# Will this change to a Trainium2 kernel pass its check?

The kernel runs 3 model parts in a row (pe, gru, lumina) on the 8 cores of one Trainium2 chip. It is written with Tile and Bass and kept as a source tree under src/, which a build step joins into one file. The check builds it, runs it in the instruction-level simulator with the race detector on, and compares the outputs with a reference. The source before the change passes.

## The change

~~~diff
--- a/src/lumina/mod.py
+++ b/src/lumina/mod.py
@@ -4,19 +4,20 @@
 from src.lumina import config as c
 AF = mybir.ActivationFunctionType
 ALU = mybir.AluOpType
-def product(nc, a, t, k, s, stream, tk):
-    pe = nc.tensor
-    stream.need(pe, tk["cond"])
-    s.ct.up(pe.transpose(a.bank_bf(2, 12), t["lvrow"][:, :], k.ident[0:12, 0:12]))
-    s.cs.wait(pe, 1)
-    for ch in range(c.K):
-        stream.need(pe, tk["w_mod"][ch // 4])
+def turn_cond(nc, a, t, k, s, stream, tk):
+    stream.need(nc.tensor, tk["cond"])
+    s.ct.up(nc.tensor.transpose(a.bank_bf(6, 12), t["lvrow"][:, :], k.ident[0:12, 0:12]))
+def product(nc, a, t, s, stream, tk, chunks):
+    s.cs.wait(nc.tensor, 1)
+    for ch in chunks:
+        stream.need(nc.tensor, tk["w_mod"][ch // 4])
         for n in range(3):
-            last = pe.matmul(a.bank(7, c.W, rows=slice(32 * n, 32 * n + 1)), lhsT=t["condb"][:, ch : ch + 1], rhs=t["w_mod"][:, ch, c.W * n : c.W * n + c.W], start=ch == 0, stop=ch == c.K - 1)
-    s.md.up(last)
+            last = nc.tensor.matmul(a.bank(7, c.W, rows=slice(32 * n, 32 * n + 1)), lhsT=t["condb"][:, ch : ch + 1], rhs=t["w_mod"][:, ch, c.W * n : c.W * n + c.W], start=ch == 0, stop=ch == c.K - 1)
+    if ch == c.K - 1:
+        s.md.up(last)
 def silu(nc, a, t, s):
     s.ct.wait(nc.scalar, 1)
-    s.cs.up(nc.scalar.activation(t["condb"][:, :], a.bank_bf(2, 12), AF.Silu))
+    s.cs.up(nc.scalar.activation(t["condb"][:, :], a.bank_bf(6, 12), AF.Silu))
 def add_bias(nc, a, t, s, stream, tk):
     s.md.wait(nc.vector, 1)
     for n in range(3):
--- a/src/pe/attention.py
+++ b/src/pe/attention.py
@@ -17,7 +17,6 @@
     if n == 0:
         s.ro.wait(nc.tensor, 12)
         s.nq.wait(nc.tensor, 3)
-        s.fr.wait(nc.tensor, 6)
         s.ht.wait(nc.tensor, 10)
     if n == 1:
         s.t1.wait(nc.tensor, 6)
--- a/src/pe/back.py
+++ b/src/pe/back.py
@@ -4,22 +4,23 @@
 from src.pe import ln_m, load, proj
 def section(tc, a, t, k, ins, stream, tk):
     nc = tc.nc
-    s = Sems(tc, "pb", own="h2 mv fin", pe="vt ct md pj fm tr", act="vec cs", dve="xa st ag fi fo hr", pool="gm bb pp px ve rs xm")
+    s = Sems(tc, "pb", own="h2 mv fin", pe="vt ct md pj fm tr", act="vec cs", dve="xa st ag fi fo hr", pool="gm bb ve rs xm")
     done = {}
     a.used.clear()
     with tc.tile_critical(name="pe_back", done=done):
         ln_m.vectors(nc, a, t, k, s, stream, tk)
-        mod.product(nc, a, t, k, s, stream, tk)
         proj.project(nc, a, t, s, "g")
         proj.project(nc, a, t, s, "e")
+        mod.turn_cond(nc, a, t, k, s, stream, tk)
+        mod.product(nc, a, t, s, stream, tk, range(6))
         ln_m.transpose(nc, a, t, k, s, "g")
         ln_m.fold_mix(nc, a, t, k, s)
+        mod.product(nc, a, t, s, stream, tk, range(6, 12))
         ln_m.transpose(nc, a, t, k, s, "e")
         ln_m.store_vectors(nc, a, t, s)
         mod.silu(nc, a, t, s)
         for own in "ge":
             ln_m.store(nc, a, t, s, nc.scalar, own)
-        mod.add_bias(nc, a, t, s, stream, tk)
         for n in range(2):
             proj.add(nc, a, t, s, "g", n)
             ln_m.stats(nc, t, s, "g", n)
@@ -32,7 +33,7 @@
         ln_m.store(nc, a, t, s, nc.vector, "g")
         ln_m.normalize(nc, t, s, "e")
         ln_m.store(nc, a, t, s, nc.vector, "e")
-        proj.prepare(nc, t, s, stream, tk)
+        mod.add_bias(nc, a, t, s, stream, tk)
         ln_m.prepare(nc, t, s)
         for own in "ge":
             ln_m.rstd(nc, t, k, s, own)
@@ -45,5 +46,5 @@
         tk |= l_load.projections(nc, t, ins, stream)
         s.gm.wait(nc.sync, 1)
         s.bb.wait(nc.sync, 2)
-        close(nc, a, s, done, "dve act pe pool", [(s.mv, ["modv"]), (s.h2, ["h2T", 0, 3])])
+        close(nc, a, s, done, "dve act pe pool", [(s.mv, ["modv", 3]), (s.h2, ["h2T", 0])])
 
--- a/src/pe/front.py
+++ b/src/pe/front.py
@@ -16,7 +16,7 @@
 def section(tc, a, t, k, ins, stream):
     nc = tc.nc
     s = Sems(tc, "pf", own="ws fin", pe="bm tr ct pj rt nr pv st2 po fl", act="be ht cd cs qb nq vv ex",
-             dve="vec st ag hr t1 qc ro sq nk kb cl fm rc nd", pool="ve rs fr wo")
+             dve="vec st ag hr t1 qc ro sq nk kb cl fm rc nd", pool="ve rs wo pp px")
     done = {}
     a.used.clear()
     with tc.tile_critical(name="pe_front", done=done):
@@ -25,7 +25,6 @@
         tk |= load.second(nc, t, ins, stream, tk)
         for i in range(c.TILES):
             ln_a.rstd(nc, t, k, s, i)
-        qkv.frame(nc, t, s)
         for op, i in steps(PE):
             if op == "T":
                 ln_a.transpose(nc, a, t, k, s, i)
@@ -85,6 +84,7 @@
         tk["w_down"] = load.down(nc, t, ins, stream, 1)
         tk |= l_load.modulation(nc, t, ins, stream)
         proj.fold_scale(nc, t, s, stream, tk)
+        proj.prepare(nc, t, s, stream, tk)
         close(nc, a, s, done, "dve act pe pool")
     return tk
 
--- a/src/pe/ln_m.py
+++ b/src/pe/ln_m.py
@@ -79,7 +79,6 @@
             for f in range(2):
                 scale(nc, t, s, eng, 4 * f + j, t["h2T"][:, 4 * f + j, 96:160], a.bank_bf(3 - j // 2, 64, at=128 * (j % 2) + 64 * f))
 def prepare(nc, t, s):
-    s.px.wait(nc.gpsimd, 2)
     for own in "ge":
         s.bb.up(nc.gpsimd.tensor_tensor(out=t["bb_" + own][:, :], in0=bc(t, own, 2), in1=bc(t, own, 3), op=ALU.mult))
 def residual(nc, t, s):
--- a/src/pe/load.py
+++ b/src/pe/load.py
@@ -22,9 +22,9 @@
 def own_rows(nc, t, ins, pid):
     g = ins["pe_x"][c.FIRST :, :].rearrange("(t s) d -> t s d", t=c.STEPS)
     for s in range(c.STEPS):
-        nc.sync.dma_start(out=t["xo_g"][16 * s : 16 * s + 16, :], in_=g[s, bass.ds(pid * 16, 16), :])
+        nc.scalar.dma_start(out=t["xo_g"][16 * s : 16 * s + 16, :], in_=g[s, bass.ds(pid * 16, 16), :])
     for n in range(2):
-        nc.sync.dma_start(out=t["xo_e"][64 * n : 64 * n + 64, :], in_=ins["pe_x"][bass.ds(pid * 64, 64), 512 * n : 512 * n + 512])
+        nc.scalar.dma_start(out=t["xo_e"][64 * n : 64 * n + 64, :], in_=ins["pe_x"][bass.ds(pid * 64, 64), 512 * n : 512 * n + 512])
 def second(nc, t, ins, stream, tk):
     k = {}
     for ticket in tk["w"] + tk["cs"] + tk["gb"] + tk["bqk"] + [tk["bv"]]:
--- a/src/pe/mlp.py
+++ b/src/pe/mlp.py
@@ -4,7 +4,7 @@
 AF = mybir.ActivationFunctionType
 ALU = mybir.AluOpType
 M = c.HIDDEN // 128
-UP_BANKS = (6, 7, 0, 1)
+UP_BANKS = (0, 1, 6, 7)
 LATE = 16
 ORDER = tuple(range(LATE, M)) + tuple(range(LATE))
 def up(nc, a, t, s, stream, tk, m):
--- a/src/pe/out.py
+++ b/src/pe/out.py
@@ -6,7 +6,7 @@
     return [(buf[:, :], t["y_g"][:, :], "R (t i) f -> S (t R i) f", {"t": 6})]
 def sends_e(t, buf):
     return [(buf[:, :], t["y_e"][:, :], "R (n m) f -> S (R m) (n f)", {"n": 2})]
-def store(nc, bufs, out):
-    return (nc.sync.dma_start(out=out[c.FIRST :, :], in_=bufs[0][:, :]),
-            nc.sync.dma_start(out=out[0 : c.FIRST, :], in_=bufs[1][:, :]))
+def store(nc, bufs, out, here):
+    return (nc.sync.dma_start(out=out[c.FIRST :, :], in_=bufs[0][:, :], cond=here),
+            nc.sync.dma_start(out=out[0 : c.FIRST, :], in_=bufs[1][:, :], cond=here))
 
--- a/src/pe/plan.py
+++ b/src/pe/plan.py
@@ -35,6 +35,8 @@
     "V": ("D", 14336, (128, 10, 192), BF),
     "bvrow": ("D", 18176, (1, 128), BF),
     "bvraw": ("D", 18432, (1, 128), BF),
+    "tmp_g": ("D", 4096, (96, 1024), F32),
+    "tmp_e": ("D", 25600, (128, 512), F32),
     "sq0": ("D", 25600, (128, 512), BF),
     "sq1": ("D", 26624, (128, 512), BF),
     "rope_tmp": ("D", 32768, (128, 2, 512), BF),
--- a/src/pe/proj.py
+++ b/src/pe/proj.py
@@ -6,17 +6,17 @@
     return t["bc_" + own][0 : OWN[own], j, :]
 def fold_scale(nc, t, s, stream, tk):
     s.ro.wait(nc.gpsimd, 12)
-    s.fr.wait(nc.gpsimd, 6)
     stream.need(nc.gpsimd, tk["bc"][0])
     for ch in range(c.K):
         stream.need(nc.gpsimd, tk["w_o"][ch // 4])
         s.wo.up(nc.gpsimd.tensor_tensor(out=t["w_o"][:, ch, :], in0=t["w_o"][:, ch, :], in1=t["bc_g"][:, 0, :], op=ALU.mult))
 def prepare(nc, t, s, stream, tk):
     pool = nc.gpsimd
+    s.nr.wait(pool, 6)
     for ticket in tk["bc"] + tk["bc_e"]:
         stream.need(pool, ticket)
     for own in "ge":
-        tmp, xb = t["bb_" + own][:, :], t["xb_" + own][:, :]
+        tmp, xb = t["tmp_" + own][:, :], t["xb_" + own][:, :]
         s.pp.up(pool.tensor_tensor(out=tmp, in0=bc(t, own, 0), in1=bc(t, own, 1), op=ALU.mult))
         s.pp.wait(pool, s.pp.count())
         s.px.up(pool.tensor_tensor(out=xb, in0=t["xo_" + own][:, :], in1=tmp, op=ALU.add))
@@ -33,7 +33,6 @@
         s.pj.up(last)
 def add(nc, a, t, s, own, n=0):
     s.pj.wait(nc.vector, n + 1 if own == "g" else 3)
-    s.px.wait(nc.vector, 1 if own == "g" else 2)
     rows, cols = slice(0, OWN[own]), slice(512 * n, 512 * n + 512)
     xb = t["xb_" + own][:, cols]
     s.xa.up(nc.vector.tensor_tensor(out=xb, in0=a.bank(n if own == "g" else 2, rows=rows), in1=xb, op=ALU.add))
--- a/src/pe/qkv.py
+++ b/src/pe/qkv.py
@@ -6,12 +6,11 @@
 def unit(m):
     at, n = c.GROUPS[m // 2]
     return (0 if m % 2 else 1), at, n, ("QA", "QB") if m % 2 else ("KA", "KB")
-def frame(nc, t, s):
-    s.rs.wait(nc.gpsimd, c.TILES)
-    jobs = [(name, slice(half, half + 64), 0.0) for name, half in (("QA", 64), ("QB", 0), ("KA", 64), ("KB", 0))]
-    for name, rows, value in jobs + [("KA", slice(64, 65), 1.0), ("KB", slice(0, 1), 1.0)]:
-        s.fr.wait(nc.gpsimd, s.fr.count())
-        s.fr.up(nc.gpsimd.memset(t[name][rows, :], value))
+def frame(nc, t):
+    for name, half in (("QA", 64), ("QB", 0), ("KA", 64), ("KB", 0)):
+        nc.vector.memset(t[name][half : half + 64, :], 0.0)
+    for name, row in (("KA", 64), ("KB", 0)):
+        nc.vector.memset(t[name][row : row + 1, :], 1.0)
 def duplicate(nc, t, s, stream, tk, j):
     for ticket in tk["cs"][3 * j : 3 * j + 3]:
         stream.need(nc.scalar, ticket)
@@ -88,7 +87,6 @@
         s.nk.up(nc.vector.tensor_reduce(out=t["ksm"][:, m // 2 : m // 2 + 1], in_=a.bank(2 + m % 2, n), axis=mybir.AxisListType.X, op=ALU.max))
     else:
         s.nr.wait(nc.scalar, m + 1)
-        s.fr.wait(nc.scalar, 6)
         for h, name in enumerate(names):
             row = slice(64 - 64 * h, 65 - 64 * h)
             last = nc.scalar.activation(t[name][row, at : at + n], a.bank(2 + m % 2, n, rows=row), AF.Copy, scale=-c.HEAD / 2 * MARGIN)
--- a/src/schedule.py
+++ b/src/schedule.py
@@ -9,7 +9,7 @@
 from src.lumina import out as l_out
 from src.lumina.plan import EARLY as LUMINA_EARLY
 from src.lumina.plan import PLAN as LUMINA_PLAN
-from src.pe import attention_true_max, back, front, load, mlp_section
+from src.pe import attention_true_max, back, front, load, mlp_section, qkv
 from src.pe import out as pe_out
 from src.pe.plan import PLAN as PE_PLAN
 def run(tc, ins, outs):
@@ -21,15 +21,16 @@
     a.place(LUMINA_EARLY)
     a.place(GRU_PLAN)
     a.place(LUMINA_PLAN)
+    load.own_rows(nc, t, ins, nc.scalar.partition_id())
     nc.vector.memset(t["ones"][:, :], 1.0)
     nc.vector.memset(t["V"][:, :, 64:128], 1.0)
     k.early(nc)
+    qkv.frame(nc, t)
     stream = Stream(tc)
     def before_mix():
         tk = front.section(tc, a, t, k, ins, stream)
         tc.no_sync_barrier()
         attention_true_max.again(tc, a, t, k)
-        load.own_rows(nc, t, ins, pid)
         k.late(nc)
         return tk
     tk = exchange.scatter(tc, [(t["recv_g"][:, :, :], t["send_g"][:, :, :]), (t["recv_e"][:, :, :], t["send_e"][:, :, :])], body=before_mix)
@@ -45,7 +46,7 @@
     exchange.scatter(tc, [(t["lrecv"][:, :, :, :], t["lsend"][:, :, :, :])], "R p n S i -> S p n R i")
     sections.project(tc, a, t, k, stream, tk)
     arrived = exchange.gather(tc, t["lh2_all"][:, :, :, :], t["lh2_own"][:, :, :], "R p q i -> S p R q i")
-    for store in (*pe_out.store(nc, y0, outs[0]), nc.sync.dma_start(out=outs[1][:, :], in_=y1[:, :])):
+    for store in (*pe_out.store(nc, y0, outs[0], pid == 0), nc.sync.dma_start(out=outs[1][:, :], in_=y1[:, :], cond=pid == 0)):
         order.behind(tc, store, arrived, "output stores run beside lumina's MLP, not beside its exchanges")
     sections.feed_forward(tc, a, t, k, stream, tk)
     exchange.scatter(tc, [(t["lpr"][:, u, :], t[f"lps{u}"][:, :]) for u in range(2)], "R (S i) f -> S (R i) f")
~~~

## Review

The diff adds tmp_g and tmp_e, moves the residual preparation into the front section and drops several waits. The question is where the tiles xo_g, xo_e, xb_g, xb_e, tmp_g, QA, KA, modv and w_mod lie in src/pe/plan.py, and which tiles share their bytes.

~~~text
$ cat -n src/pe/plan.py | sed -n '1,80p'
1	from src.common.arena import BF, F32, I32
2	PLAN = {
3	    "x": ("A", 0, (128, 10, 1024), BF),
4	    "hT": ("A", 20480, (128, 8, 1280), BF),
5	    "wraw": ("A", 40960, (128, 3, 8, 128), BF),
6	    "wqkv": ("A", 47104, (128, 3, 8, 128), BF),
7	    "hrow0": ("A", 53248, (128, 1024), BF),
8	    "hrow1": ("A", 55296, (128, 1024), BF),
9	    "hrow2": ("D", 30720, (128, 1024), BF),
10	    "qk0": ("A", 57344, (128, 2, 1280), BF),
11	    "csrow": ("A", 62464, (128, 2, 10, 32), BF),
12	    "w_down": ("A", 0, (128, 32, 1024), BF),
13	    "w_up0": ("B", 0, (128, 8, 2048), BF),
14	    "w_up1": ("B", 32768, (128, 8, 2048), BF),
15	    "w_o": ("C", 0, (128, 8, 1024), BF),
16	    "csdup": ("D", 19456, (128, 2, 10, 128), BF),
17	    "vec": ("D", 3136, (128, 48), F32),
18	    "gain": ("D", 3328, (128, 8), F32),
19	    "bqk": ("D", 3872, (128, 2), BF),
20	    "gb_a": ("D", 3424, (128, 2, 8), BF),
21	    "mv": ("D", 3456, (128, 16, 2), F32),
22	    "rs": ("D", 3584, (128, 16), F32),
23	    "beff": ("D", 3648, (128, 4), F32),
24	    "raw": ("D", 3680, (128, 2, 12), F32),
25	    "ksm": ("D", 3776, (128, 8), F32),
26	    "fm": ("D", 3808, (128, 8), F32),
27	    "flag": ("D", 3840, (1, 1), I32),
28	    "fmx": ("D", 2912, (128, 2, 3), F32),
29	    "cosT": ("D", 4096, (128, 1280), BF),
30	    "sinT": ("D", 6656, (128, 1280), BF),
31	    "QA": ("D", 9216, (128, 1280), BF),
32	    "QB": ("D", 11776, (128, 1280), BF),
33	    "KA": ("D", 28160, (128, 1280), BF),
34	    "KB": ("D", 61440, (128, 1280), BF),
35	    "V": ("D", 14336, (128, 10, 192), BF),
36	    "bvrow": ("D", 18176, (1, 128), BF),
37	    "bvraw": ("D", 18432, (1, 128), BF),
38	    "sq0": ("D", 25600, (128, 512), BF),
39	    "sq1": ("D", 26624, (128, 512), BF),
40	    "rope_tmp": ("D", 32768, (128, 2, 512), BF),
41	    "PT": ("D", 19456, (128, 3, 1024), BF),
42	    "nmx": ("D", 27648, (128, 10, 2), BF),
43	    "rc": ("D", 30720, (128, 2, 256), F32),
44	    "cl": ("D", 32768, (128, 2, 256), F32),
45	    "send_g": ("D", 34816, (128, 8, 96), BF),
46	    "send_e": ("D", 36352, (128, 8, 64), BF),
47	    "recv_g": ("D", 37376, (128, 8, 96), BF),
48	    "recv_e": ("D", 38912, (128, 8, 64), BF),
49	    "xo_g": ("D", 39936, (96, 1024), BF),
50	    "xo_e": ("D", 41984, (128, 512), BF),
51	    "bc_g": ("D", 43008, (128, 4, 1024), BF),
52	    "bc_e": ("D", 51200, (128, 4, 512), BF),
53	    "xb_g": ("D", 55296, (96, 1024), F32),
54	    "xb_e": ("D", 59392, (128, 512), F32),
55	    "h2T": ("D", 61440, (128, 8, 160), BF),
56	    "ones": ("D", 64000, (128, 128), BF),
57	    "vrow": ("D", 64256, (48, 128), BF),
58	    "hid": ("D", 4096, (128, 32, 160), BF),
59	    "bb_g": ("D", 19456, (96, 1024), F32),
60	    "bb_e": ("D", 23552, (128, 512), F32),
61	    "h2_g": ("D", 25600, (96, 1024), BF),
62	    "h2_e": ("D", 27648, (128, 512), BF),
63	    "y_g": ("D", 28672, (96, 1024), BF),
64	    "y_e": ("D", 30720, (128, 512), BF),
65	}
~~~

Lines 29 to 61 show tmp_g would cover cosT and part of sinT from 4096, tmp_e would cover sq0 and sq1 from 25600, and KB shares 61440 with h2T. They did not place modv or w_mod. The diff edits run in src/schedule.py: in what order do sections, placements, partition reads and k.early stand there?

~~~text
$ cat -n src/schedule.py | sed -n '1,60p'
1	from src.common import exchange, order
2	from src.common.arena import BF, Arena
3	from src.common.consts import Consts
4	from src.common.stream import Stream
5	from src.gru import out as gru_out
6	from src.gru import section as gru_section
7	from src.gru.plan import PLAN as GRU_PLAN
8	from src.lumina import mod, sections
9	from src.lumina import out as l_out
10	from src.lumina.plan import EARLY as LUMINA_EARLY
11	from src.lumina.plan import PLAN as LUMINA_PLAN
12	from src.pe import attention_true_max, back, front, load, mlp_section
13	from src.pe import out as pe_out
14	from src.pe.plan import PLAN as PE_PLAN
15	def run(tc, ins, outs):
16	    nc = tc.nc
17	    pid = nc.sync.partition_id()
18	    a = Arena(nc)
19	    k = Consts(tc, a)
20	    t = a.place(PE_PLAN)
21	    a.place(LUMINA_EARLY)
22	    a.place(GRU_PLAN)
23	    a.place(LUMINA_PLAN)
24	    nc.vector.memset(t["ones"][:, :], 1.0)
25	    nc.vector.memset(t["V"][:, :, 64:128], 1.0)
26	    k.early(nc)
27	    stream = Stream(tc)
28	    def before_mix():
29	        tk = front.section(tc, a, t, k, ins, stream)
30	        tc.no_sync_barrier()
31	        attention_true_max.again(tc, a, t, k)
32	        load.own_rows(nc, t, ins, pid)
33	        k.late(nc)
34	        return tk
35	    tk = exchange.scatter(tc, [(t["recv_g"][:, :, :], t["send_g"][:, :, :]), (t["recv_e"][:, :, :], t["send_e"][:, :, :])], body=before_mix)
36	    back.section(tc, a, t, k, ins, stream, tk)
37	    every = mod.gather(tc, t)
38	    mlp_section.section(tc, a, t, k, ins, stream, tk, every)
39	    y0, y1 = pe_out.buffers(nc), gru_out.buffer(nc)
40	    exchange.publish(tc, pe_out.sends_g(t, y0[0]), [y0[0][:, :]])
41	    exchange.gather(tc, t["hn_all"][:, :, :, :], t["hn_own"][:, :, :], "R p q i -> S p R q i", hold=True,
42	                    body=lambda: gru_section.section(tc, a, t, k, ins, stream, tk, every))
43	    exchange.publish(tc, pe_out.sends_e(t, y0[1]) + gru_out.sends(t, y1), [y0[1][:, :], y1[:, :]])
44	    sections.attend(tc, a, t, k, stream, tk)
45	    exchange.scatter(tc, [(t["lrecv"][:, :, :, :], t["lsend"][:, :, :, :])], "R p n S i -> S p n R i")
46	    sections.project(tc, a, t, k, stream, tk)
47	    arrived = exchange.gather(tc, t["lh2_all"][:, :, :, :], t["lh2_own"][:, :, :], "R p q i -> S p R q i")
48	    for store in (*pe_out.store(nc, y0, outs[0]), nc.sync.dma_start(out=outs[1][:, :], in_=y1[:, :])):
49	        order.behind(tc, store, arrived, "output stores run beside lumina's MLP, not beside its exchanges")
50	    sections.feed_forward(tc, a, t, k, stream, tk)
51	    exchange.scatter(tc, [(t["lpr"][:, u, :], t[f"lps{u}"][:, :]) for u in range(2)], "R (S i) f -> S (R i) f")
52	    sections.finish(tc, a, t, k)
53	    l_out.send(tc, t)
54	    l_out.store(nc, t, outs[2])
~~~

The plan lines did not show any semaphore. The diff drops the semaphore fr from front, adds pp and px there, and moves the preparation in beside fold_scale. The question is what stands before proj.prepare on each engine in src/pe/front.py.

~~~text
$ cat -n src/pe/front.py | sed -n '1,80p'
1	from src.common.sems import Sems, close
2	from src.common.warm import warm
3	from src.lumina import load as l_load
4	from src.pe import attention, ln_a, load, proj, qkv
5	from src.pe import config as c
6	PE = """H12 T0 H3 T1 H2 B K0 T2 Q0 V0 T3 V1 x0 y0 T4 c0 c1 c2 T5 K1 c3 c4 c5 Q1 T6 k0 q0 T7 k1 V2 x1 T8 q1 y1 V3 T9
7	        K2 V4 k2 Q2 x2 q2 y2"""
8	ACT = "T0 W T1 B K0 T2 Q0 D0 V0 T3 V1 D1 T4 c0 c1 c2 y0 T5 K1 c3 c4 c5 Q1 T6 T7 V2 T8 y1 V3 T9 K2 V4 Q2 y2"
9	DVE = """S0 G0 S1 N0 G1 S2 N1 A W G2 S3 N2 G3 S4 N3 G4 x0 y0 S5 N4 G5 X0 S6 N5 G6 S7 N6 G7 S8 N7 G8 S9 N8 G9 x1 y1
10	         k0 q0 N9 X1 k1 q1 x2 k2 X2 Z y2 q2"""
11	UNIT = {"K": lambda g: 2 * g, "Q": lambda g: 2 * g + 1}
12	NORM = {"x": "K", "y": "Q"}
13	def steps(order):
14	    for step in order.split():
15	        yield step[0], int(step[1:] or 0)
16	def section(tc, a, t, k, ins, stream):
17	    nc = tc.nc
18	    s = Sems(tc, "pf", own="ws fin", pe="bm tr ct pj rt nr pv st2 po fl", act="be ht cd cs qb nq vv ex",
19	             dve="vec st ag hr t1 qc ro sq nk kb cl fm rc nd", pool="ve rs fr wo")
20	    done = {}
21	    a.used.clear()
22	    with tc.tile_critical(name="pe_front", done=done):
23	        tk = load.first(nc, t, ins, stream)
24	        nc.scalar.preload_act_table_set("natural_log_exp_and_others")
25	        tk |= load.second(nc, t, ins, stream, tk)
26	        for i in range(c.TILES):
27	            ln_a.rstd(nc, t, k, s, i)
28	        qkv.frame(nc, t, s)
29	        for op, i in steps(PE):
30	            if op == "T":
31	                ln_a.transpose(nc, a, t, k, s, i)
32	            elif op == "B":
33	                ln_a.biases(nc, a, t, s, stream, tk)
34	            elif op == "H":
35	                warm(nc, a, t, i, 7)
36	            elif op in "xy":
37	                qkv.norms(nc, a, t, k, s, UNIT[NORM[op]](i))
38	            elif op == "c":
39	                qkv.table_block(nc, a, t, k, s, i)
40	            elif op == "V":
41	                qkv.values(nc, a, t, s, i)
42	            elif op in "KQ":
43	                qkv.project(nc, a, t, s, UNIT[op](i))
44	            else:
45	                qkv.rotate(nc, a, t, k, s, UNIT[op.upper()](i))
46	        for op, i in steps(ACT):
47	            if op == "D":
48	                qkv.duplicate(nc, t, s, stream, tk, i)
49	            elif op == "W":
50	                ln_a.scale_weights(nc, t, s, stream, tk, nc.scalar, range(3))
51	            elif op == "T":
52	                ln_a.evacuate(nc, a, t, s, i)
53	            elif op == "B":
54	                ln_a.store_biases(nc, a, t, s, stream, tk)
55	            elif op == "c":
56	                qkv.store_block(nc, a, t, s, i)
57	            elif op == "V":
58	                qkv.store_values(nc, a, t, s, i)
59	            elif op == "y":
60	                qkv.store_norms(nc, a, t, s, 2 * i + 1)
61	            else:
62	                qkv.add_bias(nc, a, t, s, UNIT[op](i))
63	        for op, i in steps(DVE):
64	            if op == "S":
65	                ln_a.stats(nc, t, s, stream, tk, i)
66	            elif op == "G":
67	                ln_a.aggregate(nc, t, s, i)
68	            elif op == "N":
69	                ln_a.normalize(nc, t, s, i)
70	            elif op in "xy":
71	                qkv.square(nc, t, s, UNIT[NORM[op]](i))
72	            elif op == "X":
73	                qkv.store_norms(nc, a, t, s, 2 * i)
74	            elif op == "Z":
75	                qkv.key_bound(nc, t, s)
76	            elif op == "A":
77	                ln_a.gain(nc, t, s, stream, tk)
78	            elif op == "W":
79	                ln_a.scale_weights(nc, t, s, stream, tk, nc.vector, range(3, 8))
80	            else:
~~~

The listing of src/pe/front.py stops at line 80. The diff rewrites src/pe/back.py, including its close call with modv 3 and h2T 0. The question is what stands on each engine around add_bias, and which engine passes which semaphore at the end.

~~~text
$ cat -n src/pe/back.py | sed -n '1,52p'
1	from src.common.sems import Sems, close
2	from src.lumina import load as l_load
3	from src.lumina import mod
4	from src.pe import ln_m, load, proj
5	def section(tc, a, t, k, ins, stream, tk):
6	    nc = tc.nc
7	    s = Sems(tc, "pb", own="h2 mv fin", pe="vt ct md pj fm tr", act="vec cs", dve="xa st ag fi fo hr", pool="gm bb pp px ve rs xm")
8	    done = {}
9	    a.used.clear()
10	    with tc.tile_critical(name="pe_back", done=done):
11	        ln_m.vectors(nc, a, t, k, s, stream, tk)
12	        mod.product(nc, a, t, k, s, stream, tk)
13	        proj.project(nc, a, t, s, "g")
14	        proj.project(nc, a, t, s, "e")
15	        ln_m.transpose(nc, a, t, k, s, "g")
16	        ln_m.fold_mix(nc, a, t, k, s)
17	        ln_m.transpose(nc, a, t, k, s, "e")
18	        ln_m.store_vectors(nc, a, t, s)
19	        mod.silu(nc, a, t, s)
20	        for own in "ge":
21	            ln_m.store(nc, a, t, s, nc.scalar, own)
22	        mod.add_bias(nc, a, t, s, stream, tk)
23	        for n in range(2):
24	            proj.add(nc, a, t, s, "g", n)
25	            ln_m.stats(nc, t, s, "g", n)
26	        ln_m.aggregate(nc, t, s, "g")
27	        proj.add(nc, a, t, s, "e")
28	        ln_m.stats(nc, t, s, "e")
29	        ln_m.aggregate(nc, t, s, "e")
30	        ln_m.normalize(nc, t, s, "g")
31	        ln_m.fold_out(nc, a, t, s)
32	        ln_m.store(nc, a, t, s, nc.vector, "g")
33	        ln_m.normalize(nc, t, s, "e")
34	        ln_m.store(nc, a, t, s, nc.vector, "e")
35	        proj.prepare(nc, t, s, stream, tk)
36	        ln_m.prepare(nc, t, s)
37	        for own in "ge":
38	            ln_m.rstd(nc, t, k, s, own)
39	        s.pj.wait(nc.gpsimd, 3)
40	        s.gm.up(nc.gpsimd.memset(t["gh0"][:, :], 0.0))
41	        ln_m.residual(nc, t, s)
42	        s.md.wait(nc.sync, 1)
43	        tk["w_down"] = load.down(nc, t, ins, stream, 0) + tk["w_down"]
44	        s.pj.wait(nc.sync, 3)
45	        tk |= l_load.projections(nc, t, ins, stream)
46	        s.gm.wait(nc.sync, 1)
47	        s.bb.wait(nc.sync, 2)
48	        close(nc, a, s, done, "dve act pe pool", [(s.mv, ["modv"]), (s.h2, ["h2T", 0, 3])])
~~~

The call close in the diff of src/pe/back.py now takes modv with 3 and h2T with 0 in one list. Sems is imported from src.common.sems by src/pe/front.py line 1. The question is what those lists mean, and whether the numbers name tiles, engines or banks that the semaphores release.

~~~text
$ cat -n src/common/sems.py | sed -n '1,60p'
1	ENGINES = {"pe": "tensor", "act": "scalar", "dve": "vector", "pool": "gpsimd"}
2	class Sem:
3	    def __init__(self, tc, name):
4	        self.sem = tc.alloc_semaphore(name)
5	        self.n = self.base = 0
6	        self.seen = {}
7	    def rebase(self):
8	        self.base = self.n
9	        return self
10	    def count(self):
11	        return self.n - self.base
12	    def up(self, inst, by=1):
13	        inst.then_inc(self.sem, by)
14	        self.n += by
15	        return self.count()
16	    def wait(self, engine, value):
17	        key = str(engine.engine)
18	        value += self.base
19	        if value > self.base and value > self.seen.get(key, 0):
20	            engine.wait_ge(self.sem, value)
21	            self.seen[key] = value
22	class Sems:
23	    banks = {}
24	    def __init__(self, tc, section, own="", **by_engine):
25	        for name in own.split():
26	            setattr(self, name, Sem(tc, f"{section}_{name}"))
27	        for engine, names in by_engine.items():
28	            bank = self.banks.setdefault((id(tc), engine), [])
29	            for i, name in enumerate(names.split()):
30	                if i == len(bank):
31	                    bank.append(Sem(tc, f"{engine}_{i}"))
32	                assert not hasattr(self, name), name
33	                setattr(self, name, bank[i].rebase())
34	def close(nc, a, s, done, engines, early=(), dram=()):
35	    for sem, names in early:
36	        done[(sem.sem, sem.n)] = a.whole(*names)
37	    for e in engines.split():
38	        s.fin.up(getattr(nc, ENGINES[e]).drain(fusable=True))
39	    done[(s.fin.sem, s.fin.n)] = a.touched(*[n for _, names in early for n in names]) + list(dram)
~~~

The diff splits product in src/lumina/mod.py, moves the transpose from bank 2 to bank 6 and accumulates in bank 7. The question is which rows, banks and waits add_bias and silu use there, and what mod.gather reads afterwards.

~~~text
$ cat -n src/lumina/mod.py | sed -n '1,50p'
1	from concourse import mybir
2	from src.common import exchange
3	from src.common.arena import F32
4	from src.lumina import config as c
5	AF = mybir.ActivationFunctionType
6	ALU = mybir.AluOpType
7	def product(nc, a, t, k, s, stream, tk):
8	    pe = nc.tensor
9	    stream.need(pe, tk["cond"])
10	    s.ct.up(pe.transpose(a.bank_bf(2, 12), t["lvrow"][:, :], k.ident[0:12, 0:12]))
11	    s.cs.wait(pe, 1)
12	    for ch in range(c.K):
13	        stream.need(pe, tk["w_mod"][ch // 4])
14	        for n in range(3):
15	            last = pe.matmul(a.bank(7, c.W, rows=slice(32 * n, 32 * n + 1)), lhsT=t["condb"][:, ch : ch + 1], rhs=t["w_mod"][:, ch, c.W * n : c.W * n + c.W], start=ch == 0, stop=ch == c.K - 1)
16	    s.md.up(last)
17	def silu(nc, a, t, s):
18	    s.ct.wait(nc.scalar, 1)
19	    s.cs.up(nc.scalar.activation(t["condb"][:, :], a.bank_bf(2, 12), AF.Silu))
20	def add_bias(nc, a, t, s, stream, tk):
21	    s.md.wait(nc.vector, 1)
22	    for n in range(3):
23	        row = slice(32 * n, 32 * n + 1)
24	        stream.need(nc.vector, tk["b_mod"][n])
25	        s.mv.up(nc.vector.tensor_tensor(out=t["modv"][row, :], in0=a.bank(7, c.W, rows=row), in1=t["bmod"][row, :], op=ALU.add))
26	def gather(tc, t):
27	    every = tc.nc.dram_tensor("mod_all", [8, 3, c.W], F32)
28	    exchange.gather(tc, every[:, :, :], t["modv"][0:65:32, :], "R p f -> S R p f")
29	    return every[:, :, :]
30	def columns(nc, a, t, k, s, stream, ticket):
31	    stream.need(nc.tensor, ticket)
32	    s.mt.up(nc.tensor.transpose(a.bank(5, 72), t["modrow"][:, :], k.ident32[0:72, 0:72]))
33	def store_columns(nc, a, t, s):
34	    s.mt.wait(nc.vector, 1)
35	    ps = a.bank(5, 72)
36	    nc.vector.tensor_copy(t["modT"][:, :], ps)
37	    nc.vector.tensor_copy(t["modb"][:, :], ps)
38	    s.mc.up(nc.vector.tensor_scalar(t["scaleT"][:, :], ps, 1.0, None, ALU.add))
~~~

In src/lumina/mod.py add_bias reads bank 7 rows after md. In src/common/sems.py close, lines 35 to 36, map a semaphore's final count to the listed names. The number 3 moves from h2 to mv in the close call of src/pe/back.py, line 48 before the change. Which engines read bank 3 in src/pe/ln_m.py, do they precede add_bias, and which banks do vectors and fold_mix use?

~~~text
$ cat -n src/pe/ln_m.py | sed -n '6,85p'
6	ALU = mybir.AluOpType
7	SLOT = {"g": 10, "e": 11}
8	def vectors(nc, a, t, k, s, stream, tk):
9	    for ticket in tk["vec"]:
10	        stream.need(nc.tensor, ticket)
11	    s.vt.up(nc.tensor.transpose(a.bank_bf(3, 48, at=64), t["vrow"][:, :], k.ident[0:48, 0:48]))
12	def store_vectors(nc, a, t, s):
13	    s.vt.wait(nc.scalar, 1)
14	    s.vec.up(nc.scalar.copy(t["vec"][:, :], a.bank_bf(3, 48, at=64)))
15	def mv(t, own):
16	    return t["mv"][0 : OWN[own], SLOT[own], :]
17	def rs(t, own):
18	    return t["rs"][0 : OWN[own], SLOT[own] : SLOT[own] + 1]
19	def stats(nc, t, s, own, n=0):
20	    s.xa.wait(nc.vector, n + 1 if own == "g" else 3)
21	    raw = t["raw"][0 : OWN[own], SLOT[own] - 10, 6 * n : 6 * n + 6]
22	    s.st.up(nc.vector.bn_stats(out=raw, in_=t["xb_" + own][:, 512 * n : 512 * n + 512]))
23	def aggregate(nc, t, s, own):
24	    parts = 2 if own == "g" else 1
25	    s.st.wait(nc.vector, 2 if own == "g" else 3)
26	    s.ag.up(nc.vector.bn_aggr(out=mv(t, own), in_=t["raw"][0 : OWN[own], SLOT[own] - 10, 0 : 6 * parts]))
27	    if own == "e":
28	        s.ag.wait(nc.vector, 2)
29	        s.fi.up(norm.fold_in(nc, mv(t, "e")))
30	def fold_mix(nc, a, t, k, s):
31	    s.fi.wait(nc.tensor, 1)
32	    s.fm.up(norm.fold_mix(nc, a.bank(3, 2), k.mix2, mv(t, "e")))
33	def fold_out(nc, a, t, s):
34	    s.fm.wait(nc.vector, 1)
35	    s.fo.up(nc.vector.tensor_copy(mv(t, "e"), a.bank(3, 2)))
36	    s.fo.wait(nc.vector, 1)
37	    s.fo.up(norm.fold_out(nc, mv(t, "e")))
38	def rstd(nc, t, k, s, own):
39	    if own == "g":
40	        s.ag.wait(nc.gpsimd, 1)
41	    else:
42	        s.fo.wait(nc.gpsimd, 2)
43	    s.rs.up(norm.rstd(nc, mv(t, own)[:, 1:2], rs(t, own), k.mhalf[0 : OWN[own], 0:1], c.EPS, s.ve, 1.0 if own == "g" else -1.0))
44	def normalize(nc, t, s, own):
45	    s.rs.wait(nc.vector, 1 if own == "g" else 2)
46	    s.hr.up(norm.normalize(nc, t["h2_" + own][:, :], t["xb_" + own][:, :], mv(t, own)[:, 0:1], rs(t, own)))
47	def transpose(nc, a, t, k, s, own):
48	    h = t["h2_" + own]
49	    if own == "g":
50	        s.hr.wait(nc.tensor, 1)
51	        for ch in range(c.K):
52	            ps = a.bank_bf(4 + ch // 5, 96, at=128 * (ch % 5))
53	            last = nc.tensor.transpose(ps, h[:, 128 * ch : 128 * ch + 128], k.ident[0:96, 0:96])
54	            if ch in (4, 7):
55	                s.tr.up(last)
56	    else:
57	        s.hr.wait(nc.tensor, 2)
58	        s.fo.wait(nc.tensor, 1)
59	        for j in range(4):
60	            last = nc.tensor.transpose(a.bank_bf(3 - j // 2, 128, at=128 * (j % 2)), h[:, 128 * j : 128 * j + 128], k.ident)
61	            if j % 2:
62	                s.tr.up(last)
63	def scale(nc, t, s, eng, ch, out, ps):
64	    g, b = t["vec"][:, ch : ch + 1], t["vec"][:, 8 + ch : 9 + ch]
65	    if eng is nc.scalar:
66	        s.h2.up(eng.activation(out, ps, AF.Identity, bias=b, scale=g))
67	    else:
68	        s.h2.up(eng.tensor_scalar(out, ps, g, b, ALU.mult, ALU.add))
69	def store(nc, a, t, s, eng, own):
70	    on_act = eng is nc.scalar
71	    s.vec.wait(eng, 1)
72	    if own == "g":
73	        s.tr.wait(eng, 2 if on_act else 1)
74	        for ch in range(5, 8) if on_act else range(5):
75	            scale(nc, t, s, eng, ch, t["h2T"][:, ch, 0:96], a.bank_bf(4 + ch // 5, 96, at=128 * (ch % 5)))
76	    else:
77	        s.tr.wait(eng, 4 if on_act else 3)
78	        for j in range(2, 4) if on_act else range(2):
79	            for f in range(2):
80	                scale(nc, t, s, eng, 4 * f + j, t["h2T"][:, 4 * f + j, 96:160], a.bank_bf(3 - j // 2, 64, at=128 * (j % 2) + 64 * f))
81	def prepare(nc, t, s):
82	    s.px.wait(nc.gpsimd, 2)
83	    for own in "ge":
84	        s.bb.up(nc.gpsimd.tensor_tensor(out=t["bb_" + own][:, :], in0=bc(t, own, 2), in1=bc(t, own, 3), op=ALU.mult))
85	def residual(nc, t, s):
~~~

Lines 12 to 14, 33 to 35 and 77 to 80 answer it: the vector engine reads bank 3 in fold_out and store e, both ahead of add_bias in the new order, and the scalar engine reads it in store_vectors, which raises vec, and bank 2 in store e. The diff reorders UP_BANKS in src/pe/mlp.py. Which banks, waits and bank users stand there, and does any pairing depend on that order?

~~~text
$ cat -n src/pe/mlp.py | sed -n '1,75p'
1	from concourse import mybir
2	from src.pe import config as c
3	from src.pe.proj import OWN, bc
4	AF = mybir.ActivationFunctionType
5	ALU = mybir.AluOpType
6	M = c.HIDDEN // 128
7	UP_BANKS = (6, 7, 0, 1)
8	LATE = 16
9	ORDER = tuple(range(LATE, M)) + tuple(range(LATE))
10	def up(nc, a, t, s, stream, tk, m):
11	    pe = nc.tensor
12	    half, at = m // 16, 128 * (m % 16)
13	    if m % 16 == 0:
14	        for ticket in tk["w_up", half]:
15	            stream.need(pe, ticket)
16	    s.ge.wait(pe, m - 3)
17	    ps = a.bank(UP_BANKS[m % 4], 160)
18	    for ch in range(c.K):
19	        last = pe.matmul(ps, lhsT=t[f"w_up{half}"][:, ch, at : at + 128], rhs=t["h2T"][:, ch, :], start=ch == 0, stop=ch == c.K - 1)
20	    s.up.up(last)
21	def gelu(nc, a, t, s, m):
22	    s.up.wait(nc.scalar, m + 1)
23	    s.ge.up(nc.scalar.activation(t["hid"][:, m, :], a.bank(UP_BANKS[m % 4], 160), AF.Gelu_apprx_tanh, bias=t["vec"][:, 16 + m : 17 + m]))
24	def down_g(nc, a, t, s, stream, tk, n):
25	    for i, m in enumerate(ORDER):
26	        s.ge.wait(nc.tensor, m + 1)
27	        stream.need(nc.tensor, tk["w_down"][m // 4])
28	        last = nc.tensor.matmul(a.bank(2 + n, rows=slice(0, 96)), lhsT=t["hid"][:, m, 0:96], rhs=t["w_down"][:, m, 512 * n : 512 * n + 512], start=i == 0, stop=i == M - 1)
29	    s.dn.up(last)
30	def down_e(nc, a, t, i):
31	    m = ORDER[i]
32	    for n in range(2):
33	        last = nc.tensor.matmul(a.bank(6, rows=slice(64 * n, 64 * n + 64)), lhsT=t["hid"][:, m, 96:160], rhs=t["w_down"][:, m, 512 * n : 512 * n + 512], start=i == 0, stop=i == M - 1)
34	    return last
35	def finish(nc, a, t, s, own, n=0):
36	    rows, cols = slice(0, OWN[own]), slice(512 * n, 512 * n + 512)
37	    if own == "g":
38	        s.dn.wait(nc.vector, n + 1)
39	    tmp = t["bb_" + own][:, cols]
40	    s.fy.up(nc.vector.tensor_tensor(out=tmp, in0=a.bank(2 + n if own == "g" else 6, rows=rows), in1=bc(t, own, 2)[:, cols], op=ALU.mult))
41	    s.fy.wait(nc.vector, s.fy.count())
42	    s.y.up(nc.vector.tensor_tensor(out=t["y_" + own][:, cols], in0=t["xb_" + own][:, cols], in1=tmp, op=ALU.add))
~~~

Lines 17, 23 and 33 show: up fills bank 6 at m modulo 4 equal to 2 after the change instead of 0, and down_e accumulates in bank 6. src/schedule.py line 38 calls mlp_section.section. Which gelu count stands on the tensor engine before down_e in src/pe/mlp_section.py, and which banks does that section use?

~~~text
$ cat -n src/pe/mlp_section.py | sed -n '1,60p'
1	from src.common.sems import Sems, close
2	from src.gru import drive
3	from src.gru import load as gru_load
4	from src.lumina import fold, mod, tables
5	from src.lumina import load as l_load
6	from src.pe import mlp
7	def section(tc, a, t, k, ins, stream, tk, every):
8	    nc = tc.nc
9	    s = Sems(tc, "pm", own="ge y fin", pe="mt gt bt lt up dn", act="ld", dve="mc bs lf lw lc fy se")
10	    done = {}
11	    a.used.clear()
12	    with tc.tile_critical(name="pe_mlp", done=done):
13	        tk |= gru_load.small(nc, t, ins, stream)
14	        row = stream.load(nc.sync, t["modrow"][:, :], every.rearrange("r o (c p) -> (r o c) p", p=128))
15	        s.up.wait(nc.sync, mlp.M // 2)
16	        tk |= gru_load.w_in(nc, t, ins, stream)
17	        s.up.wait(nc.sync, mlp.M)
18	        tk |= gru_load.weights(nc, t, ins, stream)
19	        s.lw.wait(nc.sync, 1)
20	        s.bt.wait(nc.sync, 1)
21	        tk |= l_load.mlp_down(nc, t, ins, stream)
22	        for m in range(mlp.M):
23	            mlp.up(nc, a, t, s, stream, tk, m)
24	            if m == 16:
25	                tables.transpose(nc, a, t, k, s)
26	                fold.head_vectors(nc, a, t, k, s, stream, tk)
27	                mod.columns(nc, a, t, k, s, stream, row)
28	            if m == 20:
29	                fold.biases(nc, a, t, s, stream, tk)
30	        for n in range(2):
31	            mlp.down_g(nc, a, t, s, stream, tk, n)
32	        for m in range(mlp.M):
33	            mlp.gelu(nc, a, t, s, m)
34	            if m == 8:
35	                tables.duplicate(nc, t, s, stream, tk)
36	        tables.store(nc, a, t, s)
37	        mod.store_columns(nc, a, t, s)
38	        fold.store(nc, a, t, s)
39	        fold.projections(nc, t, s, stream, tk)
40	        drive.selectors(nc, t, k, s)
41	        for n in range(2):
42	            mlp.finish(nc, a, t, s, "g", n)
43	        close(nc, a, s, done, "dve act pe", [(s.ge, ["hid", 0, 3]), (s.y, ["y_g"])], [every])
~~~

The section lines show 32 gelus, then no down_e call in that file, and ge releases hid, 0 and 3, so the caller of down_e is still to be found. Which lines in src/ call down_e, use cond on a DMA, fill bc_e, raise nr and ro, touch cosT, sinT, sq0 or sq1, or place w_mod, condb and lvrow?

~~~text
$ grep -rnE 'cond=|down_e\(|partition_id|\["bc_e"\]|"bc_e":|(nr|ro|px|fr)\.(up|wait)\(|t\["(cosT|sinT)"|"(cosT|sinT)"|t\[f"sq|"sq[01]"|"(w_mod|condb|lvrow|bmod|modv)": \(|def (whole|touched)' src
src/pe/proj.py:8:    s.ro.wait(nc.gpsimd, 12)
src/pe/proj.py:9:    s.fr.wait(nc.gpsimd, 6)
src/pe/proj.py:16:    for ticket in tk["bc"] + tk["bc_e"]:
src/pe/proj.py:22:        s.px.up(pool.tensor_tensor(out=xb, in0=t["xo_" + own][:, :], in1=tmp, op=ALU.add))
src/pe/proj.py:36:    s.px.wait(nc.vector, 1 if own == "g" else 2)
src/pe/mlp.py:30:def down_e(nc, a, t, i):
src/pe/front.py:84:        s.ro.wait(nc.sync, 12)
src/pe/plan.py:29:    "cosT": ("D", 4096, (128, 1280), BF),
src/pe/plan.py:30:    "sinT": ("D", 6656, (128, 1280), BF),
src/pe/plan.py:38:    "sq0": ("D", 25600, (128, 512), BF),
src/pe/plan.py:39:    "sq1": ("D", 26624, (128, 512), BF),
src/pe/plan.py:52:    "bc_e": ("D", 51200, (128, 4, 512), BF),
src/pe/ln_m.py:82:    s.px.wait(nc.gpsimd, 2)
src/pe/attention.py:18:        s.ro.wait(nc.tensor, 12)
src/pe/attention.py:20:        s.fr.wait(nc.tensor, 6)
src/pe/load.py:34:    k["bc_e"] = []
src/pe/load.py:38:        k["bc_e"].append(stream.load(nc.sync, t["bc_e"][64 * n : 64 * n + 64, :, :], t["bc_g"][64 * n : 64 * n + 64, :, 512 * n : 512 * n + 512]))
src/pe/qkv.py:13:        s.fr.wait(nc.gpsimd, s.fr.count())
src/pe/qkv.py:14:        s.fr.up(nc.gpsimd.memset(t[name][rows, :], value))
src/pe/qkv.py:32:    s.cs.up(nc.scalar.copy(t[("cosT", "sinT")[j]][:, at : at + 128 * w], a.bank(4 + x % 2, 128 * w)))
src/pe/qkv.py:60:    s.t1.up(nc.vector.tensor_tensor(out=tmp, in0=a.bank(4 + m % 2, n), in1=t["sinT"][:, cols], op=ALU.mult))
src/pe/qkv.py:61:    s.qc.up(nc.vector.tensor_tensor(out=q, in0=q, in1=t["cosT"][:, cols], op=ALU.mult))
src/pe/qkv.py:65:        s.ro.up(nc.vector.tensor_tensor(out=t[name][rows, cols], in0=q[rows], in1=tmp[rows], op=ALU.add))
src/pe/qkv.py:71:    s.nr.wait(nc.vector, m - 1)
src/pe/qkv.py:72:    s.sq.up(nc.vector.tensor_tensor(out=t[f"sq{m % 2}"][:, 0:n], in0=q, in1=q, op=ALU.mult))
src/pe/qkv.py:76:    rhs = t[f"sq{m % 2}"][:, 0:n]
src/pe/qkv.py:83:    s.nr.up(last)
src/pe/qkv.py:87:        s.nr.wait(nc.vector, m + 1)
src/pe/qkv.py:90:        s.nr.wait(nc.scalar, m + 1)
src/pe/qkv.py:91:        s.fr.wait(nc.scalar, 6)
src/gru/section.py:17:        down_e(nc, a, t, s, e, 8)
src/gru/section.py:21:        down_e(nc, a, t, s, e, 4)
src/gru/section.py:24:        down_e(nc, a, t, s, e, 6)
src/gru/section.py:38:                down_e(nc, a, t, s, e, 7)
src/gru/section.py:81:def down_e(nc, a, t, s, steps, n):
src/gru/section.py:83:        last = mlp.down_e(nc, a, t, i)
src/schedule.py:17:    pid = nc.sync.partition_id()
src/common/arena.py:42:    def whole(self, *names):
src/common/arena.py:48:    def touched(self, *but):
src/lumina/plan.py:3:    "w_mod": ("A", 0, (128, 12, 1152), BF),
(48 lines in all)
~~~

Line 83 of src/gru/section.py calls mlp.down_e, and src/pe/load.py lines 34 to 38 fill bc_e, but the list was cut before most of src/lumina. Which src/lumina lines place tiles in the D ranges that the earlier own_rows, preparation and frame memsets now write, where lie condb, lvrow and bmod, and does a DMA there already carry cond?

~~~text
$ grep -rnE 'cond=|partition_id|\("D", ([4-9]|1[0-3]|2[5-9]|30|39|4[0-2]|5[3-9]|6[0-4])[0-9]{3},|"(bmod|lvrow|condb|modv)": \(|^[A-Z]+ = \{' src/lumina
src/lumina/plan.py:2:EARLY = {
src/lumina/plan.py:4:    "modv": ("D", 14336, (65, 384), F32),
src/lumina/plan.py:5:    "bmod": ("D", 64512, (65, 384), BF),
src/lumina/plan.py:6:    "lvrow": ("D", 18688, (12, 128), BF),
src/lumina/plan.py:7:    "condb": ("D", 18944, (128, 12), BF),
src/lumina/plan.py:20:    "lraw": ("D", 4000, (128, 12), F32),
src/lumina/plan.py:21:    "lmv": ("D", 4064, (128, 4), F32),
src/lumina/plan.py:22:    "lbv": ("D", 64512, (1, 192), BF),
src/lumina/plan.py:25:PLAN = {
src/lumina/plan.py:31:    "mod2": ("D", 4096, (128, 384), F32),
src/lumina/plan.py:32:    "mod3": ("D", 5632, (128, 384), F32),
src/lumina/plan.py:33:    "mod4": ("D", 7168, (128, 384), F32),
src/lumina/plan.py:34:    "mod5": ("D", 8704, (128, 384), F32),
src/lumina/plan.py:35:    "lt32": ("D", 10240, (128, 384), F32),
src/lumina/plan.py:36:    "lxm": ("D", 11776, (128, 384), F32),
src/lumina/plan.py:37:    "lh1": ("D", 13312, (128, 384), BF),
~~~

No D tile printed for EARLY meets xo, xb or tmp; modv sits at 14336, lvrow at 18688, condb at 18944, bmod at 64512, and no lumina DMA carries cond. The diff gives output stores cond=pid == 0. Does a DMA in lib/concourse accept cond, and how does a false one count?

~~~text
$ grep -rnE 'cond: |cond=cond|cond is not None|cond_hint|def __eq__|def partition_id|core 0|core_id == 0' lib/concourse
(library or docs, not printed)
~~~

The stub lib/concourse/bass_primitives_rust.pyi gives dma_start an optional cond of type ScalarValue at line 408, and partition_id returns that type at line 388; the lines did not show how a false cond counts. Which result does the check give, given that the output comparison on the other cores and the body of a.whole were not read?

## Verdict

1. The change moves proj.prepare into front with tmp_g and tmp_e, memsets frames and loads xo before front, splits mod.product, delays add_bias and limits the stores of outs[0] and outs[1] to core 0.
2. tmp_g covers cosT and part of sinT: gpsimd waits ro 12 in fold_scale (proj.py 8) first; qkv.py 60 to 65 read the tables before ro. tmp_e covers sq0 and sq1: the new nr 6 follows their use (qkv.py 76 to 83). PT ends at 19456 + 3 x 1024 x 2 = 25600, where tmp_e begins.
3. proj.prepare no longer uses bb for its temporaries, so dropping px in back loses nothing; xb passes through front's fin (sems.py 37 to 39).
4. Main risk: banks passed to the MLP. add_bias, last on bank 7, raises mv three times; silu's bank 6 read precedes through cs and md. Names 0 and 3 likely mean bank pairs. If 3 is one bank, its vector readers precede add_bias and the scalar reader precedes vec. Closed under both meanings; a.whole was not read.
5. UP_BANKS: bank reuse waits m - 3 (mlp.py 16); pairs 0, 1 and 6, 7 finish under ge.
6. No wait cycle: silu needs vt and ct, both ahead of product; md needs fi, not w_down. w_down still waits md before covering w_mod.
7. Frames and xo likely get Tile's ordering, as V does. Open: attention_true_max.again, GRU placements, and cond on seven cores; weighed as likely harmless.

Forecast: passes.

## The check

~~~text
tile_stack_pe_gru_lumina.py: 46 modules, 2040 lines
Relative error of output 0 in the simulator: 3.132e-03
Relative error of output 1 in the simulator: 4.552e-03
Relative error of output 2 in the simulator: 4.995e-03
1 passed
~~~

## What the pass rests on

The check passed with three outputs in tolerance, so the open points on cond and bank numbers did no harm. The grep of src/ showed whole and touched at lines 42 and 48 of src/common/arena.py. Do the numbers 0 and 3 given to close name single banks or pairs, so that 3 covers the bank 7 that add_bias reads?

~~~text
$ cat -n src/common/arena.py | sed -n '1,60p'
1	from concourse import mybir
2	BF = mybir.dt.bfloat16
3	F32 = mybir.dt.float32
4	I32 = mybir.dt.int32
5	SIZE = {BF: 2, F32: 4, I32: 4}
6	REGIONS = {"A": (0, 65536), "B": (65536, 65536), "C": (131072, 16384), "D": (147456, 65344)}
7	TOTAL = 212800
8	BANK = 512
9	class Tensors(dict):
10	    def __init__(self, used):
11	        super().__init__()
12	        self.used = used
13	    def __getitem__(self, name):
14	        self.used.add(name)
15	        return super().__getitem__(name)
16	class Arena:
17	    def __init__(self, nc):
18	        self.nc = nc
19	        base = -(-nc.sbuf_base // 32) * 32
20	        self.slab = nc.alloc_sbuf_tensor("arena_slab", [128, TOTAL], mybir.dt.uint8)
21	        self.base = base
22	        self.pairs = [nc.alloc_psum_tensor(f"banks{2 * i}{2 * i + 1}", [128, 2 * BANK], F32) for i in range(4)]
23	        self.used = set()
24	        self.t = Tensors(self.used)
25	    def place(self, plan):
26	        for name, (region, offset, shape, dtype) in plan.items():
27	            start, room = REGIONS[region]
28	            size = SIZE[dtype]
29	            for n in shape[1:]:
30	                size *= n
31	            assert offset % 32 == 0 and offset + size <= room, (name, offset, size, room)
32	            assert name not in self.t, name
33	            self.t[name] = self.nc.alloc_sbuf_tensor_at(name, list(shape), dtype, offset=self.base + start + offset)
34	        return self.t
35	    def bank(self, i, cols=BANK, rows=slice(0, 128), at=0):
36	        start = BANK * (i % 2) + at
37	        assert start + cols <= 2 * BANK
38	        self.used.add(i // 2)
39	        return self.pairs[i // 2][rows, start : start + cols]
40	    def bank_bf(self, i, cols=2 * BANK, rows=slice(0, 128), at=0):
41	        return self.bank(i, cols // 2, rows, at // 2).bitcast(BF)
42	    def whole(self, *names):
43	        out = []
44	        for n in names:
45	            x = self.pairs[n] if isinstance(n, int) else dict.__getitem__(self.t, n)
46	            out.append(x[tuple(slice(None) for _ in x.shape)])
47	        return out
48	    def touched(self, *but):
49	        names = [n for n in self.used if n not in but]
50	        return self.whole(*sorted(names, key=str))
~~~

Lines 22 and 38 to 45 answer it: integers are bank pairs, so 3 is banks 6 and 7, and add_bias reads bank 7 of that pair. src/pe/back.py passes done to tile_critical. Where does lib/concourse/tile.py define tile_critical and done?

~~~text
$ grep -rnE 'def tile_critical|\bdone\b' lib/concourse/tile.py
(library or docs, not printed)
~~~

The hits in lib/concourse/tile.py at lines 633, 650 and 2281 concern sends and barriers, so they did not show the meaning of done. Where in lib/concourse is tile_critical declared with that argument?

~~~text
$ grep -rnE 'def tile_critical|done: |done=|``done``|`done`' lib/concourse/tile_rust.pyi
(library or docs, not printed)
~~~

The stub lib/concourse/tile_rust.pyi declares tile_critical at line 849 with done at line 854, mapping a semaphore and count to access patterns. Do the lines there say whether a later critical section waits at each engine's entry, at an access, or for every listed semaphore?

~~~text
$ cat -n lib/concourse/tile_rust.pyi | sed -n '845,900p'
(library or docs, not printed)
~~~

The stub lines 849 to 855 declare done but did not say how a later section waits, so that stays unproved. Arena lines 22 and 38 to 45 make 3 the pair of banks 6 and 7. Does the check object when that pair is released by h2 again while add_bias stays behind the last vector store?

In src/pe/back.py close, mv at its count of three releases pair 3, banks 6 and 7, after add_bias has read bank 7. With pair 3 under h2 again, its release follows the scalings into h2T, which on the vector engine stand before add_bias. In the MLP section, mlp.up on the tensor engine at m = 3 writes bank 7 with the order 0, 1, 6, 7, and likely no wait then orders that write after the reads in add_bias, so a data race on bank 7 should be reported.

~~~diff
--- a/src/pe/back.py
+++ b/src/pe/back.py
@@ -46,5 +46,5 @@
         tk |= l_load.projections(nc, t, ins, stream)
         s.gm.wait(nc.sync, 1)
         s.bb.wait(nc.sync, 2)
-        close(nc, a, s, done, "dve act pe pool", [(s.mv, ["modv", 3]), (s.h2, ["h2T", 0])])
+        close(nc, a, s, done, "dve act pe pool", [(s.mv, ["modv"]), (s.h2, ["h2T", 0, 3])])
 
~~~

A data race: the race detector should report the tensor engine's write of bank 7 in mlp.up against the vector engine's read in add_bias, likely as a RaceCondition on the tensor banks67.

~~~text
tile_stack_pe_gru_lumina.py: 46 modules, 2040 lines
E   concourse.bass_interp.WorkerRaceCondition: Worker process crashed during simulation: 1 (exit code 1), 2 (exit code 1), 3 (exit code 1), 4 (exit code 1), 5 (exit code 1), 6 (exit code 1), 7 (exit code 1), 8 (exit code 1)
E   Worker 1 raised bass_rust.PsumBankConflict: PSUM bank conflict (core 0): PE WRITE(banks67) and the earlier DVE READ(banks67) both use PSUM bank 7, partitions 0-31, and nothing orders them: the earlier instruction is DVE instruction #169 and engine PE is only synchronized with DVE instructions through #168. Two engines may not access one 2048-byte PSUM bank within the same 32-partition quadrant at the same time, reads included and whether or not their bytes overlap (here partitions 0-0 on DVE and 0-127 on PE): the bank is one single-ported RAM per partition and the hardware does not arbitrate. On trn2 the NEFF runs to completion and NRT reports TRAINIUM_NC_ERROR_TYPE_PSUM_COLLISION (NRT_EXEC_COMPLETED_WITH_ERR, code 1004), a colliding read can return corrupted data and a colliding Activation or DVE write is mostly dropped; measured for every pairing of a PE write, an Activation read or write and a DVE read or write in one block, clean across quadrants and across banks. Order the two with a semaphore wait, or put them on different banks. (neuron-cc's scheduler fences such pairs, in
E   Prior Instruction I-2016 : DVE TensorTensor wait:S[load_SP_7]>=64 out=[dt.float32@timed_kernel/modv_173_set:[[384, 1], [1, 384]]] in=[dt.float32@banks67_set+512:[[1024, 1], [1, 384]], dt.bfloat16@timed_kernel/bmod_174_set:[[384, 1], [1, 384]]] op=AluOpType.add  update:S[pb_mv]++1 layer=timed_kernel
E   Current Instruction I-2158 :  PE Matmult out=[dt.float32@banks67_set+512:[[1024, 128], [1, 160]]] in=[dt.bfloat16@timed_kernel/h2T_162_set:[[1280, 128], [1, 160]], dt.bfloat16@timed_kernel/w_up0_118_set+384:[[16384, 128], [1, 128]]] start_tensor_calc=True stop_tensor_calc=False tile_size=(128, 128) tile_position=(0, 0)  layer=timed_kernel
E   Prior READ AP: PhysicalAccessPattern(ap=[[1024, 1], [1, 384]], offset=512, dtype=dt.float32, dynamic_ap_info=None, memref='banks67', memsetref='banks67_set', shape_register=None, bass_ap=None)
E   Current WRITE AP: PhysicalAccessPattern(ap=[[1024, 128], [1, 160]], offset=512, dtype=dt.float32, dynamic_ap_info=None, memref='banks67', memsetref='banks67_set', shape_register=None, bass_ap=None)
E   Prior Instruction Traceback:
E     File "test_sim_stack_pe_gru_lumina.py", line 1161, in test_tile_stack_pe_gru_lumina
E       _rtest()
E     File "test_sim_stack_pe_gru_lumina.py", line 867, in test_tile_stack_pe_gru_lumina
E       _ret = tile_stack_pe_gru_lumina_kernel(tc, ins, outs)
E     File "src/main.py:8, in tile_stack_pe_gru_lumina_kernel
E       schedule__run(tc, ins, outs)
E     File "src/schedule.py:37, in schedule__run
E       pe_back__section(tc, a, t, k, ins, stream, tk)
E     File "src/pe/back.py:36, in pe_back__section
E       lumina_mod__add_bias(nc, a, t, s, stream, tk)
E     File "src/lumina/mod.py:26, in lumina_mod__add_bias
E       s.mv.up(nc.vector.tensor_tensor(out=t["modv"][row, :], in0=a.bank(7, lumina_config__W, rows=row), in1=t["bmod"][row, :], op=lumina_mod__ALU.add))
E   Current Instruction Traceback:
E     File "test_sim_stack_pe_gru_lumina.py", line 1161, in test_tile_stack_pe_gru_lumina
E       _rtest()
E     File "test_sim_stack_pe_gru_lumina.py", line 867, in test_tile_stack_pe_gru_lumina
E       _ret = tile_stack_pe_gru_lumina_kernel(tc, ins, outs)
E     File "src/main.py:8, in tile_stack_pe_gru_lumina_kernel
E       schedule__run(tc, ins, outs)
E     File "src/schedule.py:39, in schedule__run
E       pe_mlp_section__section(tc, a, t, k, ins, stream, tk, every)
E     File "src/pe/mlp_section.py:23, in pe_mlp_section__section
E       pe_mlp__up(nc, a, t, s, stream, tk, m)
E     File "src/pe/mlp.py:19, in pe_mlp__up
E       last = pe.matmul(ps, lhsT=t[f"w_up{half}"][:, ch, at : at + 128], rhs=t["h2T"][:, ch, :], start=ch == 0, stop=ch == pe_config__K - 1)
E   (The other workers' errors are in this exception's `raised`, and on stderr.)
1 failed
~~~

## Why

In src/pe/back.py the change moves add_bias, whose three reads of PSUM bank 7 raise mv, behind the last vector-engine store into h2T, and its close call hands pair 3 (banks 6 and 7) from h2 to mv. That version passed. With only pair 3 put back under h2, worker 1 raised PsumBankConflict: the tensor engine's matmul in mlp.up wrote bank 7 while synchronized with vector instructions only through #168, and the read in add_bias is #169. The runs do not isolate the other edits, such as the nr wait, UP_BANKS or cond. In these runs, pair 3 held where the last vector-engine increment of its releasing semaphore came with or after the last add_bias read, and failed where that increment stood before add_bias.

Read before the verdict: src/pe/plan.py:1-80, src/schedule.py:1-60, src/pe/front.py:1-80, src/pe/back.py:1-52, src/common/sems.py:1-60, src/lumina/mod.py:1-50, src/pe/ln_m.py:6-85, src/pe/mlp.py:1-75, src/pe/mlp_section.py:1-60.
